# Will this change to a Trainium2 kernel pass its check?

The kernel runs 3 model parts in a row (unet, mamba780, pythia1b) on the 8 cores of one Trainium2 chip. It is written with Tile and Bass and kept as a source tree under src/, which a build step joins into one file. The check builds it, runs it in the instruction-level simulator with the race detector on, and compares the outputs with a reference. The source before the change passes.

## The change

~~~diff
--- a/src/common/exchange.py
+++ b/src/common/exchange.py
@@ -8,10 +8,12 @@
     return k.pool.remote_dma_broadcast_einops(dst, src, remote_sem=arrived, local_sem=local, rearrange=pattern)
 def arrival(k, n, piece):
     return k.sem(f"ag{n % 2}{piece}")
+def sent(k, n):
+    return k.sem(f"agl{n % 2}"), PIECES * (n // 2 + 1)
 def gather160(k, n, buf, wide, fold, cut, sem, value):
     width = wide.shape[1]
     js = width // 128
-    local = k.sem(f"agl{n}")
+    local = k.sem(f"agl{n % 2}")
     def straight(piece, a, b):
         to_all(k, buf[:, 0:8, a:b], wide[:, a:b], "R p t -> S p R t", arrival(k, n, piece), local)
     k.pool.wait_ge(sem, value - 1)
--- a/src/pythia/output.py
+++ b/src/pythia/output.py
@@ -1,4 +1,4 @@
-from src.common.exchange import deal, to_all
+from src.common.exchange import deal, to_rank0
 from src.common.kernel import ALU
 from src.common.stream import issue_by, loaded
 from src.pythia.config import TOK, UP
@@ -37,7 +37,7 @@
     for g in GROUPS:
         deal(k, s["rv"][:, g], s["po"][32 * g : 32 * g + TOK, :], "R (S a) c -> S (R a) c", k.sem("po.r"), k.sem("mg.l"))
 def rows(k, bank):
-    s, pe, v, p = k.sb, k.pe, k.dve, k.pool
+    s, pe, v, n = k.sb, k.pe, k.dve, TOK // 8
     pe.wait_ge(k.sem("po.r"), 64)
     pe.wait_ge(k.sem("w.b"), 32)
     for lhs, rhs in ((s["pick"][0:TOK, 80:112], lambda g: s["rv"][:, g]), (s["ones_bf"][0:2, 0:32], lambda g: s["pbias"][:, 512 * g : 512 * g + 512])):
@@ -47,7 +47,10 @@
     mm.then_inc(k.sem("po.pe"), 1)
     v.wait_ge(k.sem("po.pe"), 2)
     v.tensor_copy(s["y2s"][:], bank[:]).then_inc(k.sem("po.dv"), 1)
-    p.wait_ge(k.sem("po.dv"), 4)
-    for g in GROUPS:
-        to_all(k, s["y2row"][:, 512 * g : 512 * g + 512], s["y2s"][32 * g : 32 * g + TOK // 8, :], "R a c -> S (R a) c", k.sem("po.y"), k.sem("mg.l"))
+    def moves(r):
+        return [(s["y2row"][n * r : n * r + n, 512 * g : 512 * g + 512], s["y2s"][32 * g : 32 * g + n, :]) for g in GROUPS]
+    for eng in (k.pool, k.act):
+        eng.wait_ge(k.sem("po.dv"), 4)
+    issue_by(k.act, k.sem("po.own"), moves(0))
+    to_rank0(k, moves, "po.y")
 
--- a/src/schedule.py
+++ b/src/schedule.py
@@ -1,6 +1,6 @@
 from concourse import mybir
 from src.common import arena, stream
-from src.common.exchange import GAIN, PIECES, arrival, on_rank0_wait, sends_done
+from src.common.exchange import GAIN, arrival, on_rank0_wait, sends_done, sent
 from src.common.kernel import BF
 from src.common.warm import warm
 from src.common.tables import EXP, GELU, SILU, SQRT, load_table
@@ -10,7 +10,7 @@
 from src.unet.config import TAPS
 def after_sends(k, n, *engs):
     for eng in engs:
-        eng.wait_ge(k.sem(f"agl{n}"), PIECES)
+        eng.wait_ge(*sent(k, n))
 def after_gather(k, n, *engs):
     for eng in engs:
         eng.wait_ge(arrival(k, n, "B"), 16 * (n // 2 + 1))
@@ -200,12 +200,13 @@
     rows.stored(k, 1)
     p_output.rows(k, b[0])
     rows.stored(k, 2)
-    k.pool.wait_ge(k.sem("po.y"), 64)
-    for n in range(5):
-        k.pool.wait_ge(k.sem(f"agl{n}"), PIECES)
-    k.pool.wait_ge(k.sem("mg.l"), 16 * 16)
+    k.pool.wait_ge(k.sem("po.own"), 64)
+    on_rank0_wait(k, "po.y", GAIN, "y2.ok")
+    for n in (3, 4):
+        k.pool.wait_ge(*sent(k, n))
+    k.pool.wait_ge(k.sem("mg.l"), 16 * 12)
     k.pool.wait_ge(k.sem("mr.l"), 16 * 3)
-    sends_done(k, 4)
+    sends_done(k, 5)
 def store(k, out, dram):
     with k.tc.If(k.rank(k.sp) == 0):
         k.nc.sync.dma_start(out=out, in_=dram)
@@ -218,7 +219,7 @@
     y1 = [k.nc.dram_tensor(f"y1_rows{j}", [128, 1536], BF) for j in range(3)]
     with arena.section(k, "unet"):
         unet_layer(k)
-    with arena.section(k, "mamba", [("y0.ok", [y0]), *((f"y1.{j}", [y1[j]]) for j in range(3))]):
+    with arena.section(k, "mamba", [("y0.ok", [y0]), *((f"y1.{j}", [y1[j]]) for j in range(3)), ("y2.ok", [])]):
         mamba_stream(k, y0)
         mamba_layer(k, y0)
         pythia_layer(k, y1)
@@ -230,5 +231,5 @@
             store(k, k.outs[0][:, half], y0[:, half])
         for j, i in enumerate(rows.BLOCKS):
             store(k, k.outs[1][128 * i : 128 * i + 128], y1[j][:, :])
-        k.nc.sync.dma_start(out=k.outs[2], in_=k.sb["y2row"][:])
+        store(k, k.outs[2], k.sb["y2row"][:])
 
--- a/src/unet/attention.py
+++ b/src/unet/attention.py
@@ -1,4 +1,4 @@
-from src.common.exchange import PIECES
+from src.common.exchange import sent
 from src.common.kernel import ACT, ALU, AXIS
 from src.common.tables import EXP_LN, load_table
 from src.unet import qkv
@@ -102,7 +102,7 @@
     a.activation(s[rec][:], s[rec][:], ACT.Exp, scale=-1.0).then_inc(ln, 1)
     v.wait_ge(ln, 2 + 2 * i)
     if i == 0:
-        v.wait_ge(k.sem("agl2"), PIECES)
+        v.wait_ge(*sent(k, 2))
     v.tensor_tensor(s[h][:], mixed, s[rec][:], ALU.mult).then_inc(k.sem("un.h"), 1)
 def run(k, act_gap):
     load_table(k, EXP_LN)
--- a/src/unet/conv.py
+++ b/src/unet/conv.py
@@ -1,4 +1,4 @@
-from src.common.exchange import PIECES, arrival, gather160
+from src.common.exchange import arrival, gather160, sent
 from src.common.groupnorm import DVE_STEPS, combine, moments, moments_both
 from src.common.kernel import ACT, ALU, BF
 from src.common.stream import loaded
@@ -33,7 +33,7 @@
 def activate(k, n, src0, src1, func):
     s, a, h = k.sb, k.act, k.sem("un.h")
     if n:
-        a.wait_ge(k.sem(f"agl{n - 1}"), PIECES)
+        a.wait_ge(*sent(k, n - 1))
     a.wait_ge(k.sem("gn.dv"), DVE_STEPS * n + 19)
     a.activation(s["h0"][:], src0, func, bias=s["gn_bi"][:, 0:1], scale=s["gn_sc"][:, 0:1]).then_inc(h, 1)
     a.wait_ge(k.sem("gn.dv"), DVE_STEPS * n + 20)
~~~

## Review

The change merges five local send semaphores into two by parity and moves the y2 rows to a send to rank 0. This read asks how src/common/exchange.py defines to_all, to_rank0, on_rank0_wait, sends_done, GAIN and PIECES.

~~~text
$ cat -n src/common/exchange.py | sed -n '1,80p'
1	from concourse.bass import Dst, RemoteDMATransfer
2	from concourse.replica_groups import get_cc_xor_peer_info
3	from src.common.kernel import CORES
4	PIECES = 64
5	def to_all(k, dst, src, pattern, arrived, local, **sizes):
6	    return k.pool.remote_dma_broadcast_einops(dst, src, remote_sem=arrived, local_sem=local, repeat=pattern, sizes=sizes or None)
7	def deal(k, dst, src, pattern, arrived, local):
8	    return k.pool.remote_dma_broadcast_einops(dst, src, remote_sem=arrived, local_sem=local, rearrange=pattern)
9	def arrival(k, n, piece):
10	    return k.sem(f"ag{n % 2}{piece}")
11	def gather160(k, n, buf, wide, fold, cut, sem, value):
12	    width = wide.shape[1]
13	    js = width // 128
14	    local = k.sem(f"agl{n}")
15	    def straight(piece, a, b):
16	        to_all(k, buf[:, 0:8, a:b], wide[:, a:b], "R p t -> S p R t", arrival(k, n, piece), local)
17	    k.pool.wait_ge(sem, value - 1)
18	    straight("A", 0, cut)
19	    k.pool.wait_ge(sem, value)
20	    for h in range(2):
21	        to_all(k, buf[:, 8 + h, 0:width], fold[h : 32 * js : 2, :], "R (j c) t -> S (R c) (j t)", arrival(k, n, "F"), local, j=js)
22	    straight("B", cut, width)
23	def engines(rank):
24	    mask = get_cc_xor_peer_info(rank, rank).peer_dma_mask
25	    return [e for e in range(16) if mask >> e & 1]
26	GAIN = sum(len(engines(r)) for r in range(1, CORES))
27	def to_rank0(k, moves, sem):
28	    for arm in k.pool.switch_core_id(n=128):
29	        r = arm.logical % CORES
30	        if r == 0:
31	            k.pool.nop()
32	            continue
33	        peer = get_cc_xor_peer_info(arm.logical, r)
34	        assert peer.peer_dma_mask == sum(1 << e for e in engines(r))
35	        pieces = [([src], [Dst(dst, rid=peer.peer_routing_id, pnc=peer.peer_pid, write_sem=k.sem(sem))]) for dst, src in moves(r)]
36	        k.pool.remote_dma_fused([RemoteDMATransfer(dma_engine_mask=peer.peer_dma_mask, pieces=pieces)], local_sem=k.sem("p2p"))
37	def on_rank0_wait(k, sem, value, ready):
38	    for arm in k.pool.switch_core_id(n=128):
39	        if arm.logical % CORES == 0:
40	            k.pool.wait_ge(k.sem(sem), value)
41	        else:
42	            k.pool.nop()
43	    k.pool.nop().then_inc(k.sem(ready), 1)
44	def sends_done(k, calls):
45	    for arm in k.pool.switch_core_id(n=128):
46	        r = arm.logical % CORES
47	        if r:
48	            k.pool.wait_ge(k.sem("p2p"), calls * len(engines(r)))
49	        else:
50	            k.pool.nop()
~~~

exchange.py lines 27 to 36 send one fused transfer per rank to rank 0, with every piece carrying write_sem, and lines 44 to 48 wait on p2p for calls * len(engines(r)). This read asks how src/schedule.py orders the streams.

~~~text
$ cat -n src/schedule.py | sed -n '1,80p'
1	from concourse import mybir
2	from src.common import arena, stream
3	from src.common.exchange import GAIN, PIECES, arrival, on_rank0_wait, sends_done
4	from src.common.kernel import BF
5	from src.common.warm import warm
6	from src.common.tables import EXP, GELU, SILU, SQRT, load_table
7	from src.mamba import conv as m_conv, decay, gate, norm, output as m_output, plan as mamba, prep, proj, rows, ssd
8	from src.pythia import attention as p_attention, ffn, norm as p_norm, output as p_output, plan as pythia, prep as p_prep, qkv as p_qkv
9	from src.unet import attention, conv, load, output, plan as unet
10	from src.unet.config import TAPS
11	def after_sends(k, n, *engs):
12	    for eng in engs:
13	        eng.wait_ge(k.sem(f"agl{n}"), PIECES)
14	def after_gather(k, n, *engs):
15	    for eng in engs:
16	        eng.wait_ge(arrival(k, n, "B"), 16 * (n // 2 + 1))
17	def unet_layer(k):
18	    load.dmas(k)
19	    stream.issue(k, unet.L_C1, unet.taps(k, 1, TAPS[:2]))
20	    q, key = unet.query_key(k, "q"), unet.query_key(k, "k")
21	    load.turn(k)
22	    prep.columns_begin(k)
23	    rows.squares_begin(k)
24	    prep.masks(k)
25	    conv.block1(k)
26	    load.late_dmas(k)
27	    after_gather(k, 0, k.act)
28	    prep.dmas(k)
29	    warm(k, 27, k.ps[7])
30	    conv.convolve1(k)
31	    after_gather(k, 0, k.sp, k.pool)
32	    stream.issue_by(k.pool, k.sem("w.qkv"), pythia.attention(k, "q", 0, 8))
33	    stream.issue(k, unet.L_C2, unet.taps(k, 2, TAPS) + q[:1])
34	    conv.block2(k)
35	    after_sends(k, 1, k.sp, k.act)
36	    stream.issue(k, unet.L_K, key[:1] + q[1:] + key[1:])
37	    stream.issue_by(k.act, k.sem("w.v"), unet.value(k))
38	    stream.issue_by(k.act, k.sem("w.o"), unet.out(k))
39	    warm(k, 25, k.ps[0])
40	    conv.convolve2(k)
41	    after_sends(k, 1, k.pool)
42	    stream.issue_by(k.pool, k.sem("w.qkv"), pythia.attention(k, "q", 8, 16))
43	    conv.block3(k)
44	    after_gather(k, 2, k.sp)
45	    first, later = mamba.loads(k)
46	    stream.issue(k, mamba.L_U, first + pythia.early(k) + later)
47	    after_gather(k, 2, k.pool)
48	    stream.issue_by(k.pool, k.sem("w.dt"), mamba.dt_loads(k))
49	    stream.issue_by(k.pool, k.sem("w.qkv"), pythia.attention(k, "v", 0, 8))
50	    prep.columns(k, k.ps[7])
51	    prep.diagonals(k)
52	    warm(k, 24, k.ps[5])
53	    attention.run(k, p_prep.dmas)
54	    conv.send(k, 3, "gB")
55	    k.pe.wait_ge(k.sem("un.h"), 8)
56	    p_prep.keys(k, range(0, 3), (k.ps[4], k.ps[5]), k.ps[7])
57	    prep.gains(k)
58	    warm(k, 3, k.ps[7])
59	    output.project(k)
60	    prep.late_gains(k)
61	    p_prep.columns(k, k.ps[6])
62	    p_prep.keys(k, range(3, 6), (k.ps[0], k.ps[1]), k.ps[7])
63	def mamba_stream(k, y0):
64	    after_gather(k, 4, k.sp)
65	    stream.issue(k, mamba.L_O, mamba.output_loads(k) + pythia.values(k) + pythia.up(k, 0) + pythia.up(k, 1))
66	    output.own_rows(k, y0)
67	def mamba_layer(k, y0):
68	    b = k.ps
69	    k.pe.wait_ge(k.sem("pk.ac"), 6)
70	    output.turn_rows(k)
71	    norm.squares(k)
72	    proj.first(k, (b[3], b[1], b[2]))
73	    proj.dt(k, b[0])
74	    norm.sums(k, b[7])
75	    proj.channels(k, b[4], 128)
76	    decay.steps(k, b[0])
77	    proj.channels(k, b[5], 256)
78	    decay.cumulate(k, b[0])
79	    decay.fades(k, 0, b[7])
80	    norm.spread(k, b[6])
~~~

This read asks which waits close the pythia layer, and what orders the stores at the end of the kernel.

~~~text
$ cat -n src/schedule.py | sed -n '161,236p'
161	    rows.partial_pe(k, 6, b[2], (k.sem("mg.t"), 4))
162	    rows.copy(k, 6, b[2])
163	    p_norm.variance(k, b[6][:, 336:360])
164	    load_table(k, EXP)
165	    rows.partial_pe(k, 7, b[7], rows.copied(k, 0))
166	    rows.partial_pe(k, 8, b[5], rows.copied(k, 1))
167	    p_norm.affine(k, 0, "ha")
168	    p_norm.affine(k, 1, "hm")
169	    p_output.begin(k)
170	    k.pe.wait_ge(*rows.copied(k, 2))
171	    for i, out in enumerate((b[4][:, 0:48], b[4][:, 48:96], b[6][:, 0:48])):
172	        p_qkv.project(k, i, out)
173	    rows.copy(k, 7, b[7])
174	    rows.copy(k, 8, b[5])
175	    rows.partial_send(k, 2)
176	    on_rank0_wait(k, "un.rows", GAIN, "y0.ok")
177	    k.pe.wait_ge(*rows.copied(k, 3))
178	    p_qkv.finish(k, b[4][:, 0:96], b[6][:, 0:48], b[0])
179	    k.pe.wait_ge(*rows.copied(k, 5))
180	    p_attention.scores(k, b[3], b[1])
181	    p_attention.softmax(k, b[1])
182	    rows.squares_scale(k)
183	    ffn.up(k, b[0], range(0, 4))
184	    k.pe.wait_ge(k.sem("pq.dv"), 3)
185	    p_attention.turn(k, b[3], b[4])
186	    p_attention.mix(k, b[6])
187	    ffn.up(k, b[0], range(4, 8))
188	    load_table(k, GELU)
189	    ffn.gelu(k, b[0])
190	    for j, bank in ((0, b[2]), (1, b[7])):
191	        rows.finish(k, j, bank, rows.copied(k, 8))
192	        rows.send(k, y1[j], j)
193	    p_output.partial(k, b[1])
194	    p_output.send(k, b[1])
195	def last_rows(k, y1):
196	    b = k.ps
197	    rows.finish(k, 2, b[5])
198	    rows.send(k, y1[2], 2)
199	    rows.stored(k, 0)
200	    rows.stored(k, 1)
201	    p_output.rows(k, b[0])
202	    rows.stored(k, 2)
203	    k.pool.wait_ge(k.sem("po.y"), 64)
204	    for n in range(5):
205	        k.pool.wait_ge(k.sem(f"agl{n}"), PIECES)
206	    k.pool.wait_ge(k.sem("mg.l"), 16 * 16)
207	    k.pool.wait_ge(k.sem("mr.l"), 16 * 3)
208	    sends_done(k, 4)
209	def store(k, out, dram):
210	    with k.tc.If(k.rank(k.sp) == 0):
211	        k.nc.sync.dma_start(out=out, in_=dram)
212	def run(k):
213	    arena.place(k, unet.PLAN)
214	    arena.place(k, mamba.PLAN)
215	    arena.place(k, pythia.PLAN)
216	    arena.banks(k)
217	    y0 = k.nc.dram_tensor("y0_rows", [512, 1280], BF)
218	    y1 = [k.nc.dram_tensor(f"y1_rows{j}", [128, 1536], BF) for j in range(3)]
219	    with arena.section(k, "unet"):
220	        unet_layer(k)
221	    with arena.section(k, "mamba", [("y0.ok", [y0]), *((f"y1.{j}", [y1[j]]) for j in range(3))]):
222	        mamba_stream(k, y0)
223	        mamba_layer(k, y0)
224	        pythia_layer(k, y1)
225	        last_rows(k, y1)
226	        p_output.biases(k)
227	        k.sp.wait_ge(*stream.loaded(k, pythia.L_DN1))
228	    with k.tc.manual_schedule(engines={mybir.EngineType.SP}):
229	        for half in (slice(0, 640), slice(640, 1280)):
230	            store(k, k.outs[0][:, half], y0[:, half])
231	        for j, i in enumerate(rows.BLOCKS):
232	            store(k, k.outs[1][128 * i : 128 * i + 128], y1[j][:, :])
233	        k.nc.sync.dma_start(out=k.outs[2], in_=k.sb["y2row"][:])
~~~

src/schedule.py lines 203 to 208 hold the final Pool waits, and lines 229 to 233 the stores. Open hazards: agl parity semaphores reached by another gather, memory read too early by a send, po.y and p2p counts, the Act queue in rows, the y2row bytes, and y2.ok guarding the last store. Which lines touch agl, PIECES, mg.l, p2p, to_rank0, gather160 and the po semaphores?

~~~text
$ grep -rnE 'agl|PIECES|mg\.l|p2p|to_rank0|gather160|"po\.|GAIN|after_sends|after_gather|arrival\(|y2row|y2s' src
src/mamba/norm.py:11:            eng.wait_ge(arrival(k, GATHER, piece), value)
src/mamba/output.py:38:    here, sent = k.sem("mg.r24"), k.sem("mg.l")
src/mamba/rows.py:1:from src.common.exchange import GAIN, deal, on_rank0_wait, to_rank0
src/mamba/rows.py:10:    deal(k, s["rx"][:, :, 0:1280], s["xt"][:, 0:3], "R (S a) i c -> S a i (R c)", k.sem("mr.x"), k.sem("mg.l"))
src/mamba/rows.py:28:        deal(k, k.sb["ssr"][32 * n : 32 * n + ROWS], k.sb["ssq"][:], "R (S a) i -> S a R i", k.sem("mr.s"), k.sem("mg.l"))
src/mamba/rows.py:76:    to_rank0(k, moves, f"mo.rows{j}")
src/mamba/rows.py:79:    on_rank0_wait(k, f"mo.rows{j}", GAIN, f"y1.{j}")
src/pythia/output.py:8:    k.dve.tensor_scalar(k.sb["eye8"][:], k.sb["eye"][:], 0.125, None, ALU.mult).then_inc(k.sem("po.dv"), 1)
src/pythia/output.py:9:    k.dve.memset(k.sb["mixT"][:, :, TOK:32], 0.0).then_inc(k.sem("po.dv"), 1)
src/pythia/output.py:18:    for wait in ((k.sem("po.dv"), 2), (k.sem("pn.ac"), 1), loaded(k, L_PO), (k.sem("pa.dv"), 11)):
src/pythia/output.py:31:    mm.then_inc(k.sem("po.pe"), 1)
src/pythia/output.py:33:    s, v, p, dv = k.sb, k.dve, k.pool, k.sem("po.dv")
src/pythia/output.py:34:    v.wait_ge(k.sem("po.pe"), 1)
src/pythia/output.py:38:        deal(k, s["rv"][:, g], s["po"][32 * g : 32 * g + TOK, :], "R (S a) c -> S (R a) c", k.sem("po.r"), k.sem("mg.l"))
src/pythia/output.py:41:    pe.wait_ge(k.sem("po.r"), 64)
src/pythia/output.py:47:    mm.then_inc(k.sem("po.pe"), 1)
src/pythia/output.py:48:    v.wait_ge(k.sem("po.pe"), 2)
src/pythia/output.py:49:    v.tensor_copy(s["y2s"][:], bank[:]).then_inc(k.sem("po.dv"), 1)
src/pythia/output.py:50:    p.wait_ge(k.sem("po.dv"), 4)
src/pythia/output.py:52:        to_all(k, s["y2row"][:, 512 * g : 512 * g + 512], s["y2s"][32 * g : 32 * g + TOK // 8, :], "R a c -> S (R a) c", k.sem("po.y"), k.sem("mg.l"))
src/pythia/plan.py:12:PLAN += pack("UA", 1280, [("y2row", (TOK, 2048), BF)])
src/pythia/plan.py:19:PLAN += pack("MA", 0, [("rv", (TOK, 4, 512), BF), ("po", (P, 512), BF), ("y2s", (P, 512), BF), ("smx", (TOK, 4), F32)])
src/schedule.py:3:from src.common.exchange import GAIN, PIECES, arrival, on_rank0_wait, sends_done
src/schedule.py:11:def after_sends(k, n, *engs):
src/schedule.py:13:        eng.wait_ge(k.sem(f"agl{n}"), PIECES)
src/schedule.py:14:def after_gather(k, n, *engs):
src/schedule.py:16:        eng.wait_ge(arrival(k, n, "B"), 16 * (n // 2 + 1))
src/schedule.py:27:    after_gather(k, 0, k.act)
src/schedule.py:31:    after_gather(k, 0, k.sp, k.pool)
src/schedule.py:35:    after_sends(k, 1, k.sp, k.act)
src/schedule.py:41:    after_sends(k, 1, k.pool)
src/schedule.py:44:    after_gather(k, 2, k.sp)
src/schedule.py:47:    after_gather(k, 2, k.pool)
src/schedule.py:64:    after_gather(k, 4, k.sp)
src/schedule.py:176:    on_rank0_wait(k, "un.rows", GAIN, "y0.ok")
src/schedule.py:203:    k.pool.wait_ge(k.sem("po.y"), 64)
src/schedule.py:205:        k.pool.wait_ge(k.sem(f"agl{n}"), PIECES)
src/schedule.py:206:    k.pool.wait_ge(k.sem("mg.l"), 16 * 16)
src/schedule.py:233:        k.nc.sync.dma_start(out=k.outs[2], in_=k.sb["y2row"][:])
src/common/project.py:10:    k.pe.wait_ge(arrival(k, n, "A"), value)
(63 lines in all)
~~~

This read asks how src/pythia/output.py writes y2s and sends the rows before the change, and what the bank holds.

~~~text
$ cat -n src/pythia/output.py | sed -n '1,60p'
1	from src.common.exchange import deal, to_all
2	from src.common.kernel import ALU
3	from src.common.stream import issue_by, loaded
4	from src.pythia.config import TOK, UP
5	from src.pythia.plan import L_DN0, L_DN1, L_PO
6	GROUPS = range(4)
7	def begin(k):
8	    k.dve.tensor_scalar(k.sb["eye8"][:], k.sb["eye"][:], 0.125, None, ALU.mult).then_inc(k.sem("po.dv"), 1)
9	    k.dve.memset(k.sb["mixT"][:, :, TOK:32], 0.0).then_inc(k.sem("po.dv"), 1)
10	def biases(k):
11	    k.sp.wait_ge(k.sem("pf.pe"), 1)
12	    issue_by(k.sp, k.sem("w.b"), [(k.sb["pbias"][i : i + 1, :], k.ins[f"pythia1b_{x}"].unsqueeze(0)) for i, x in enumerate(("b_o", "b_down"))])
13	def partial(k, bank):
14	    s, pe = k.sb, k.pe
15	    def add(g, lhs, rhs, a, b, start=False, stop=False):
16	        n = lhs.shape[1]
17	        return pe.matmul(bank[32 * g : 32 * g + n, a:b], lhs, rhs, start=start, stop=stop, skip_group_check=True, tile_position=(0, 32 * g))
18	    for wait in ((k.sem("po.dv"), 2), (k.sem("pn.ac"), 1), loaded(k, L_PO), (k.sem("pa.dv"), 11)):
19	        pe.wait_ge(*wait)
20	    for m in range(2):
21	        for g in GROUPS:
22	            add(g, s["mixT"][:, m], s["pwo"][:, m, 512 * g : 512 * g + 512], 0, 512, start=(m == 0))
23	    for i in range(4):
24	        for g in GROUPS:
25	            add(g, s["xT"][:, 4 * g + i], s["eye8"][:], 128 * i, 128 * i + 128)
26	    for wait in (loaded(k, L_DN0), loaded(k, L_DN1), (k.sem("pf.ac"), 1)):
27	        pe.wait_ge(*wait)
28	    for j in range(UP):
29	        for g in GROUPS:
30	            mm = add(g, s["hid"][:, j], s["wdown"][:, j, 512 * g : 512 * g + 512], 0, 512, stop=(j == UP - 1))
31	    mm.then_inc(k.sem("po.pe"), 1)
32	def send(k, bank):
33	    s, v, p, dv = k.sb, k.dve, k.pool, k.sem("po.dv")
34	    v.wait_ge(k.sem("po.pe"), 1)
35	    v.tensor_copy(s["po"][:], bank[:]).then_inc(dv, 1)
36	    p.wait_ge(dv, 3)
37	    for g in GROUPS:
38	        deal(k, s["rv"][:, g], s["po"][32 * g : 32 * g + TOK, :], "R (S a) c -> S (R a) c", k.sem("po.r"), k.sem("mg.l"))
39	def rows(k, bank):
40	    s, pe, v, p = k.sb, k.pe, k.dve, k.pool
41	    pe.wait_ge(k.sem("po.r"), 64)
42	    pe.wait_ge(k.sem("w.b"), 32)
43	    for lhs, rhs in ((s["pick"][0:TOK, 80:112], lambda g: s["rv"][:, g]), (s["ones_bf"][0:2, 0:32], lambda g: s["pbias"][:, 512 * g : 512 * g + 512])):
44	        for g in GROUPS:
45	            mm = pe.matmul(bank[32 * g : 32 * g + 32, :], lhs, rhs(g), start=(lhs.shape[0] == TOK), stop=(lhs.shape[0] == 2), skip_group_check=True,
46	                           tile_position=(0, 32 * g))
47	    mm.then_inc(k.sem("po.pe"), 1)
48	    v.wait_ge(k.sem("po.pe"), 2)
49	    v.tensor_copy(s["y2s"][:], bank[:]).then_inc(k.sem("po.dv"), 1)
50	    p.wait_ge(k.sem("po.dv"), 4)
51	    for g in GROUPS:
52	        to_all(k, s["y2row"][:, 512 * g : 512 * g + 512], s["y2s"][32 * g : 32 * g + TOK // 8, :], "R a c -> S (R a) c", k.sem("po.y"), k.sem("mg.l"))
~~~

output.py lines 41 to 52 feed y2s from the po.r rows, and plan.py line 12 places y2row at 1280 in UA. The grep was cut at 40 of 63 lines. This read asks how arena.section and its ready list treat the entry with an empty list of tensors.

~~~text
$ cat -n src/common/arena.py | sed -n '1,37p'
1	from contextlib import contextmanager
2	from src.common.kernel import BF, F32, P
3	BASE, END = 16640, 229344
4	SIZES = dict(CONST=8192, UW=33280, UG=23040, UA=19968, MO=9216, PK=49152, MA=27648, MW=29696, YT=7680, SPARE=4832)
5	START, _at = {}, BASE
6	for _name, _size in SIZES.items():
7	    START[_name] = _at
8	    _at += _size
9	assert _at <= END and not any(x % 256 for x in START.values()), START
10	def pack(region, byte, tensors):
11	    rows = []
12	    for name, shape, dtype in tensors:
13	        size = 2 if dtype == BF else 4
14	        for n in shape[1:]:
15	            size *= n
16	        rows.append((name, shape, dtype, region, byte))
17	        byte += (size + 31) // 32 * 32
18	    assert byte <= SIZES[region], (region, name, byte)
19	    return rows
20	def place(k, plan):
21	    for name, shape, dtype, region, byte in plan:
22	        k.sb[name] = k.nc.alloc_sbuf_tensor_at(name, list(shape), dtype, offset=START[region] + byte)
23	def banks(k):
24	    for i in range(8):
25	        k.ps[i] = k.nc.alloc_psum_tensor(f"bank{i}", [P, 512], F32)
26	@contextmanager
27	def section(k, name, ready=(), engines=("pe", "act", "dve", "pool", "sp")):
28	    k.sb.touched, k.ps.touched, done = frozenset(), frozenset(), {}
29	    with k.tc.tile_critical(name=name, done=done):
30	        yield
31	        tiles = [t[:] for t in (*(k.sb[n] for n in sorted(k.sb.touched)), *(k.ps[i] for i in sorted(k.ps.touched)))]
32	        for e in engines:
33	            fin = k.sem(f"{name}.{e}")
34	            getattr(k, e).nop().then_inc(fin, 1)
35	            done[(fin, 1)] = tiles
36	        for sem, tensors in ready:
37	            done[(k.sem(sem), 1)] = [t[:] for t in tensors]
~~~

This read asks how rows.py uses to_rank0 for y1 with its moves, as a pattern to set against the new sends with four pieces.

~~~text
$ cat -n src/mamba/rows.py | sed -n '1,79p'
1	from src.common.exchange import GAIN, deal, on_rank0_wait, to_rank0
2	from src.common.kernel import ALU, AXIS
3	from src.common.roots import by_pool
4	from src.mamba.config import CH, EPS, INNER, ROWS
5	BLOCKS = (2, 1, 0)
6	WHO = "ddadaaaaa"
7	def residual(k):
8	    s, p = k.sb, k.pool
9	    p.wait_ge(k.sem("un.y"), 4)
10	    deal(k, s["rx"][:, :, 0:1280], s["xt"][:, 0:3], "R (S a) i c -> S a i (R c)", k.sem("mr.x"), k.sem("mg.l"))
11	def repeat(k):
12	    k.pool.wait_ge(k.sem("mr.x"), 16)
13	    k.pool.tensor_copy(k.sb["rx"][:, :, 1280:CH], k.sb["rx"][:, :, 0:256]).then_inc(k.sem("mr.dup"), 1)
14	def spread(k, j, bank, *waits):
15	    s, i = k.sb, BLOCKS[j]
16	    for wait in ((k.sem("mr.dup"), 1), *waits):
17	        k.pe.wait_ge(*wait)
18	    for n in range(3):
19	        mm = k.pe.matmul(bank[32 * n : 32 * n + 32, :], s["eye_bf"][0:ROWS, 0:32], s["rx"][:, i, 512 * n : 512 * n + 512], tile_position=(0, 32 * n))
20	    mm.then_inc(k.sem("mr.sp"), 1)
21	    k.act.wait_ge(k.sem("mr.sp"), j + 1)
22	    k.act.copy(s["rxs"][:, i], bank[0:96, :]).then_inc(k.sem("mr.rx"), 1)
23	def squares_begin(k):
24	    k.pool.memset(k.sb["ssr"][:], 1.0)
25	def squares_send(k):
26	    k.pool.wait_ge(k.sem("mg.sq"), 3)
27	    for n in range(3):
28	        deal(k, k.sb["ssr"][32 * n : 32 * n + ROWS], k.sb["ssq"][:], "R (S a) i -> S a R i", k.sem("mr.s"), k.sem("mg.l"))
29	def squares_scale(k):
30	    v, dv, rs = k.dve, k.sem("mr.dv"), k.sb["rs"][:]
31	    v.wait_ge(k.sem("mr.s"), 48)
32	    v.tensor_reduce(rs, k.sb["ssr"][:].rearrange("p r i -> p i r"), AXIS.X, ALU.add).then_inc(dv, 1)
33	    v.wait_ge(dv, 1)
34	    v.tensor_scalar(rs, rs, 1.0 / INNER, EPS, ALU.mult, ALU.add).then_inc(dv, 1)
35	    k.pool.wait_ge(dv, 2)
36	    by_pool(k, rs).then_inc(k.sem("mr.pool"), 1)
37	def copied(k, x):
38	    return k.sem(f"mr.e{WHO[x]}"), WHO[: x + 1].count(WHO[x])
39	def partial_pe(k, x, bank, *waits):
40	    s, pe, i, n = k.sb, k.pe, BLOCKS[x // 3], x % 3
41	    for wait in ((k.sem("mg.t"), 2 + x // 3), *waits):
42	        pe.wait_ge(*wait)
43	    for m in range(3):
44	        mm = pe.matmul(bank[:], s["gT"][:, m, 128 * i : 128 * i + 128], s["wor"][:, m, 512 * n : 512 * n + 512], start=(m == 0), stop=(m == 2))
45	    mm.then_inc(k.sem("mr.pe"), 1)
46	def copy(k, x, bank):
47	    j, n = x // 3, x % 3
48	    eng = {"a": k.act, "d": k.dve}[WHO[x]]
49	    dst = (k.sb["pb"][:, j] if j < 2 else k.sb["pb2"][:])[:, 512 * n : 512 * n + 512]
50	    eng.wait_ge(k.sem("mr.pe"), x + 1)
51	    (eng.copy if WHO[x] == "a" else eng.tensor_copy)(dst, bank[:]).then_inc(copied(k, x)[0], 1)
52	def partial_send(k, j):
53	    k.pool.wait_ge(k.sem("mg.r24"), 64)
54	    for x in range(3 * j, 3 * j + 3):
55	        k.pool.wait_ge(*copied(k, x))
56	    src = k.sb["pb"][:, j] if j < 2 else k.sb["pb2"][:]
57	    deal(k, k.sb["rb"][:, BLOCKS[j]], src, "R (S a) c -> S (R a) c", k.sem(f"mr.r{j}"), k.sem("mr.l"))
58	def finish(k, j, bank, *waits):
59	    s, pe, v, i = k.sb, k.pe, k.dve, BLOCKS[j]
60	    for wait in ((k.sem(f"mr.r{j}"), 16), *waits):
61	        pe.wait_ge(*wait)
62	    for n in range(3):
63	        mm = pe.matmul(bank[32 * n : 32 * n + 32, :], s["pick"][:, 0:32], s["rb"][:, i, 512 * n : 512 * n + 512], tile_position=(0, 32 * n))
64	    mm.then_inc(k.sem("mr.fin"), 1)
65	    for wait in ((k.sem("mr.fin"), j + 1), (k.sem("mr.pool"), 1), (k.sem("mr.rx"), 3)):
66	        v.wait_ge(*wait)
67	    v.scalar_tensor_tensor(s["yb"][0:96, i], bank[0:96, :], s["rs"][:, i : i + 1], s["rxs"][:, i], ALU.mult, ALU.add).then_inc(k.sem("mr.y"), 1)
68	def send(k, dram, j):
69	    out = dram.rearrange("(s a) c -> s a c", s=8)
70	    def moves(r):
71	        return [(out[r, :, 512 * n : 512 * n + 512], k.sb["yb"][32 * n : 32 * n + ROWS, BLOCKS[j]]) for n in range(3)]
72	    k.pool.wait_ge(k.sem("mr.y"), j + 1)
73	    k.act.wait_ge(k.sem("mr.y"), j + 1)
74	    for dst, src in moves(0):
75	        k.act.dma_start(out=dst, in_=src).then_inc(k.sem(f"mo.own{j}"), 16)
76	    to_rank0(k, moves, f"mo.rows{j}")
77	def stored(k, j):
78	    k.pool.wait_ge(k.sem(f"mo.own{j}"), 48)
79	    on_rank0_wait(k, f"mo.rows{j}", GAIN, f"y1.{j}")
~~~

This read asks in which order src/unet/conv.py issues its gathers and what each waits on before it is sent.

~~~text
$ cat -n src/unet/conv.py | sed -n '1,80p'
1	from src.common.exchange import PIECES, arrival, gather160
2	from src.common.groupnorm import DVE_STEPS, combine, moments, moments_both
3	from src.common.kernel import ACT, ALU, BF
4	from src.common.stream import loaded
5	from src.unet.config import B1, B2, BA, CHUNKS, CUT, G1, G2, GA, POS, S1, S2, TAPS, ZERO
6	from src.unet import load
7	from src.unet.plan import L_C1, L_C2
8	def convolve(k, c, w, ready, g, wide, fold, between=None):
9	    pe, cv = k.pe, k.sem("un.cv")
10	    def taps(chunks, a, b, begin, end):
11	        for n, j in enumerate(TAPS):
12	            lo, hi = max(a, 1 - j), min(b, POS + 1 - j)
13	            pe.wait_ge(*ready[n])
14	            for ch in chunks:
15	                mm = pe.matmul(wide[:, lo:hi], w[:, ch, j, 0:128], g[:, ch, lo + j - 1 : hi + j - 1], start=(begin and n + ch == 0),
16	                               stop=(end and n == 2 and ch == 7), skip_group_check=True)
17	        return mm
18	    pe.wait_ge(arrival(k, c, "A"), 16)
19	    taps(range(8), 0, CUT - 1, True, False)
20	    pe.wait_ge(arrival(k, c, "F"), 32)
21	    taps((8, 9), 0, POS, False, False)
22	    pe.wait_ge(arrival(k, c, "B"), 16)
23	    taps(range(8), CUT - 1, POS, False, True).then_inc(cv, 1)
24	    if between:
25	        between(k)
26	    for n, j in enumerate(TAPS):
27	        for ch in range(CHUNKS):
28	            for q in range(4):
29	                lo, hi = max(128 * q, 1 - j), min(128 * q + 128, POS + 1 - j)
30	                mm = pe.matmul(fold[32 * q : 32 * q + 32, lo - 128 * q : hi - 128 * q], w[:, ch, j, 128:160], g[:, ch, lo + j - 1 : hi + j - 1],
31	                               start=(n + ch == 0), stop=(n == 2 and ch == CHUNKS - 1), tile_position=(0, 32 * q))
32	    mm.then_inc(cv, 1)
33	def activate(k, n, src0, src1, func):
34	    s, a, h = k.sb, k.act, k.sem("un.h")
35	    if n:
36	        a.wait_ge(k.sem(f"agl{n - 1}"), PIECES)
37	    a.wait_ge(k.sem("gn.dv"), DVE_STEPS * n + 19)
38	    a.activation(s["h0"][:], src0, func, bias=s["gn_bi"][:, 0:1], scale=s["gn_sc"][:, 0:1]).then_inc(h, 1)
39	    a.wait_ge(k.sem("gn.dv"), DVE_STEPS * n + 20)
40	    a.activation(s["h1"][:], src1, func, bias=s["gn_bi"][:, 1:2], scale=s["gn_sc"][:, 1:2]).then_inc(h, 1)
41	def send(k, n, buf):
42	    gather160(k, n, k.sb[buf], k.sb["h0"][:], k.sb["h1"], CUT, k.sem("un.h"), 2 * n + 2)
43	def block1(k):
44	    s, vec, v, a = k.sb, k.sb["vec"], k.dve, k.act
45	    wide, fold = k.ps[0][:].bitcast(BF)[:, 0:512], k.ps[1][:].bitcast(BF)[:, 0:128]
46	    v.wait_ge(k.sem("in.pe"), 1)
47	    k.pe.wait_ge(k.sem("in.grp"), 1)
48	    moments_both(k, 0, wide, fold)
49	    load.first_vectors(k)
50	    combine(k, 0, vec[:, G1], vec[:, B1], vec[:, ZERO])
51	    a.wait_ge(k.sem("gn.dv"), 2)
52	    a.copy(s["x0"][:], wide)
53	    a.copy(s["x1"][:], fold)
54	    activate(k, 0, wide, fold, ACT.Silu)
55	    send(k, 0, "gA")
56	def convolve1(k):
57	    ready = [loaded(k, L_C1), loaded(k, L_C1 + 1), (k.sem("w.c1"), 48)]
58	    convolve(k, 0, k.sb["wc1"], ready, k.sb["gA"], k.ps[4], k.ps[5], load.vectors)
59	def block2(k):
60	    vec, v, cv = k.sb["vec"], k.dve, k.sem("un.cv")
61	    wide, fold = k.ps[4][:], k.ps[5][:, 0:128]
62	    v.wait_ge(k.sem("in.dv"), 9)
63	    for a, src in enumerate((wide, fold)):
64	        v.wait_ge(cv, 1 + a)
65	        moments(k, 1, a, src, vec[:, S1])
66	    combine(k, 1, vec[:, G2], vec[:, B2], vec[:, S1])
67	    activate(k, 1, wide, fold, ACT.Silu)
68	    send(k, 1, "gB")
69	def convolve2(k):
70	    convolve(k, 1, k.sb["wc2"], [loaded(k, L_C2 + n) for n in range(3)], k.sb["gB"], k.ps[2], k.ps[3])
71	def block3(k):
72	    s, vec, v, cv, dv = k.sb, k.sb["vec"], k.dve, k.sem("un.cv"), k.sem("un.res")
73	    v.wait_ge(k.sem("un.h"), 2)
74	    for a, (out, bank, x) in enumerate((("xn0", k.ps[2][:], "x0"), ("xn1", k.ps[3][:, 0:128], "x1"))):
75	        v.wait_ge(cv, 3 + a)
76	        v.scalar_tensor_tensor(s[out][:], bank, vec[:, S2, a : a + 1], s[x][:], ALU.add, ALU.add).then_inc(dv, 1)
77	        v.wait_ge(dv, 1 + a)
78	        moments(k, 2, a, s[out][:], vec[:, ZERO])
79	    combine(k, 2, vec[:, GA], vec[:, BA], vec[:, ZERO])
80	    activate(k, 2, s["xn0"][:], s["xn1"][:], ACT.Identity)
~~~

deal and to_all share mg.l, and gathers 0, 2, 4 share agl0, which reaches 192; gather 2 waits on un.h from Act after line 36, so the first pair is ordered. This read asks in which order src/unet/attention.py writes h0 and h1 and where the DVE wait on gather 2 stands.

~~~text
$ cat -n src/unet/attention.py | sed -n '60,139p'
60	    a.wait_ge(k.sem("un.st"), 2 + rt if rt < 3 else 6)
61	    for i, b in enumerate(TURNED[rt % 2]):
62	        a.activation(s["pt"][:, i, rt], k.ps[b][:], ACT.Exp).then_inc(ex, 1)
63	def shared(k, pair):
64	    pe, a, s, ex = k.pe, k.act, k.sb, k.sem("un.ex")
65	    pe.wait_ge(ex, 8 if pair == 0 else 10)
66	    for rt in range(2):
67	        for half in range(2):
68	            r = slice(256 * pair + 128 * rt, 256 * pair + 128 * rt + 128)
69	            bank, cols = k.ps[TURNED[pair][half]], slice(256 * rt, 256 * rt + 256)
70	            mm = scores_t(k, bank, cols, 64 * half, s["ks"][:, r], s["qs"][:], s["mrowc"][:])
71	    mm.then_inc(k.sem("un.st"), 1)
72	    a.wait_ge(k.sem("un.st"), 7 + pair)
73	    for half in range(2):
74	        src = k.ps[TURNED[pair][half]][:].rearrange("p (r t) -> p r t", r=2)
75	        a.activation(s["ptc"][:, 2 * pair : 2 * pair + 2, 256 * half : 256 * half + 256], src, ACT.Exp).then_inc(ex, 1)
76	def mix_own(k, rt):
77	    k.pe.wait_ge(k.sem("un.ex"), 2 * rt + 3 if rt < 3 else 10)
78	    if rt == 0:
79	        k.pe.wait_ge(k.sem("un.mx"), 12)
80	    for bank in (0, 1):
81	        for head in range(2):
82	            val = k.sb["ones_bf"][:, 0:64] if bank else k.sb["v0"][:, rt, 64 * head : 64 * head + 64]
83	            mm = k.pe.matmul(k.ps[bank][64 * head : 64 * head + 64, :], val, k.sb["pt"][:, head, rt], start=(rt == 0), stop=(rt == 3),
84	                             tile_position=(0, 64 * head))
85	    if rt == 3:
86	        mm.then_inc(k.sem("un.st"), 1)
87	def mix_shared(k):
88	    k.pe.wait_ge(k.sem("un.ex"), 14)
89	    for rt in range(4):
90	        for bank, val in ((6, k.sb["v0"][:, rt, 128:160]), (7, k.sb["ones_bf"][:, 0:32])):
91	            for j in range(4):
92	                mm = k.pe.matmul(k.ps[bank][32 * j : 32 * j + 32, 0:128], val, k.sb["ptc"][:, rt, 128 * j : 128 * j + 128],
93	                                 start=(rt == 0), stop=(rt == 3), tile_position=(0, 32 * j))
94	    mm.then_inc(k.sem("un.st"), 1)
95	def normalize(k, i):
96	    a, v, s = k.act, k.dve, k.sb
97	    rec, mixed, sums, h = (("rec0", k.ps[0][:], k.ps[1][:], "h0"), ("rec1", k.ps[6][:, 0:128], k.ps[7][:, 0:128], "h1"))[i]
98	    ln = k.sem("un.ln")
99	    a.wait_ge(k.sem("un.st"), 9 + i)
100	    a.activation(s[rec][:], sums, ACT.Ln).then_inc(ln, 1)
101	    a.wait_ge(ln, 1 + 2 * i)
102	    a.activation(s[rec][:], s[rec][:], ACT.Exp, scale=-1.0).then_inc(ln, 1)
103	    v.wait_ge(ln, 2 + 2 * i)
104	    if i == 0:
105	        v.wait_ge(k.sem("agl2"), PIECES)
106	    v.tensor_tensor(s[h][:], mixed, s[rec][:], ALU.mult).then_inc(k.sem("un.h"), 1)
107	def run(k, act_gap):
108	    load_table(k, EXP_LN)
109	    qkv.query_key(k)
110	    qkv.shared_query(k)
111	    qkv.evacuate(k, act_gap)
112	    score(k, 0)
113	    score(k, 1)
114	    qkv.shared_key(k)
115	    score(k, 2)
116	    qkv.value(k, (0, 1))
117	    score(k, 3)
118	    qkv.value(k, (2, 3))
119	    for t in range(4):
120	        maximum(k, t)
121	    qkv.evacuate_value(k)
122	    score(k, 4)
123	    minus_max(k, k.ps[0], ((0, 0, range(4)), (64, 1, range(4))), 8)
124	    k.act.wait_ge(k.sem("un.st"), 1)
125	    k.act.copy(k.sb["mrow"][:], k.ps[0][:]).then_inc(k.sem("un.ex"), 1)
126	    own(k, 0)
127	    own(k, 1)
128	    score(k, 5)
129	    maximum(k, 4)
130	    maximum(k, 5)
131	    own(k, 2)
132	    minus_max(k, k.ps[6], ((0, 2, (0, 1)), (64, 2, (2, 3))), 12)
133	    own(k, 3)
134	    mix_own(k, 0)
135	    mix_own(k, 1)
136	    shared(k, 0)
137	    mix_own(k, 2)
138	    shared(k, 1)
139	    mix_own(k, 3)
~~~

Which tiles of the mamba and unet plans lie in UA and MA, for the bytes of y2row and y2s?

~~~text
$ grep -rnE '"UA"|"MA"|"xt"|"yT"' src
src/mamba/proj.py:5:    y, w = k.sb["yT"], k.sb["wub"]
src/mamba/proj.py:10:    y, w = k.sb["yT"], k.sb["wdt"]
src/mamba/proj.py:16:    whole(k, bank[:, 0:384], lambda ch: k.sb["wub"][:, ch, U + at : U + at + 128], lambda ch: k.sb["yT"][:, ch], k.sem("mj.pe"))
src/mamba/proj.py:18:    y, w = k.sb["yT"], k.sb["wz"]
src/mamba/norm.py:8:    y, sq = k.sb["yT"], k.sb["sq"]
src/mamba/output.py:12:    turn(k, [(dst, s["yT"][:, ch, 384 - LAST : 384]) for ch, dst in enumerate(rows)]).then_inc(k.sem("mo.xp"), 1)
src/mamba/rows.py:10:    deal(k, s["rx"][:, :, 0:1280], s["xt"][:, 0:3], "R (S a) i c -> S a i (R c)", k.sem("mr.x"), k.sem("mg.l"))
src/mamba/plan.py:15:PLAN += pack("MA", 7680, [("rb", (P, 3, CH), BF)])
src/mamba/plan.py:16:PLAN += pack("UA", 6400, [
src/mamba/plan.py:19:PLAN += pack("UA", 19456, [("wcol", (P, 10), BF), ("pick", (P, 112), BF)])
src/mamba/plan.py:20:PLAN += pack("UA", 2560, [("xrow", (LAST, CH), BF), ("xres", (P, 12, LAST), BF)])
src/mamba/plan.py:21:PLAN += pack("MA", 0, [("sq", (P, CHUNKS, 384), BF)])
src/mamba/plan.py:22:PLAN += pack("MA", 0, [("sz", (P, 3, MINE), BF), ("mg", (P, 3, MINE), BF), ("gT", (P, 3, 384), BF), ("sqj", (P, MINE), BF)])
src/mamba/plan.py:23:PLAN += pack("MA", 7680, [("Rb", (P, 384), F32), ("uS", (P, 5, 392), BF), ("valT", (P, 3, 384), BF), ("putT", (P, 384), BF), ("getT", (P, 384), BF)])
src/mamba/plan.py:24:PLAN += pack("MA", 16992, [
src/mamba/plan.py:31:PLAN += pack("MA", 16992, [("rxs", (96, 3, 512), BF)])
src/pythia/plan.py:7:PLAN += pack("MA", 0, [("kp", (P, TOK, HEAD), BF)])
src/pythia/plan.py:12:PLAN += pack("UA", 1280, [("y2row", (TOK, 2048), BF)])
src/pythia/plan.py:13:PLAN += pack("UA", 6400, [
src/pythia/plan.py:19:PLAN += pack("MA", 0, [("rv", (TOK, 4, 512), BF), ("po", (P, 512), BF), ("y2s", (P, 512), BF), ("smx", (TOK, 4), F32)])
src/unet/output.py:15:    gather160(k, 4, s["yT"], s["x0"][:, 0:384], s["x1"], CUT, y, 2)
src/unet/output.py:22:    v.tensor_copy(s["xt"][:, :, 0:128], bank[:, 0:512].rearrange("p (i c) -> p i c", i=4)).then_inc(y, 1)
src/unet/output.py:23:    v.tensor_copy(s["xt"][:, :, 128:160], bank[:, 512:640].rearrange("p (j c) -> p j c", j=4)).then_inc(y, 1)
src/unet/output.py:28:    k.sp.dma_start(out=rows_view(dram)[:, :, 0:MINE], in_=k.sb["xt"][:]).then_inc(k.sem("un.own"), 16)
src/unet/output.py:31:    to_rank0(k, lambda r: [(rows_view(dram)[:, :, MINE * r : MINE * r + MINE], k.sb["xt"][:])], "un.rows")
src/unet/plan.py:7:    ("groups_f", (P, 512), F32, "UA", 14944),
src/unet/plan.py:18:    ("xt", (P, 4, MINE), BF, "UA", 0),
src/unet/plan.py:19:    ("x0", (P, 512), BF, "UA", 1280),
src/unet/plan.py:20:    ("x1", (P, 128), BF, "UA", 2304),
src/unet/plan.py:21:    ("xn0", (P, 512), F32, "UA", 2560),
src/unet/plan.py:22:    ("xn1", (P, 128), F32, "UA", 4608),
src/unet/plan.py:23:    ("h0", (P, 512), BF, "UA", 5120),
src/unet/plan.py:24:    ("h1", (P, 128), BF, "UA", 6144),
src/unet/plan.py:25:    ("vrow", (16, MINE), BF, "UA", 6400),
src/unet/plan.py:26:    ("vrow4", (16, 128), BF, "UA", 6720),
src/unet/plan.py:27:    ("vec", (P, 11, 2), F32, "UA", 6976),
src/unet/plan.py:28:    ("gn_st", (P, 12), F32, "UA", 7072),
src/unet/plan.py:29:    ("gn_mv", (P, 4), F32, "UA", 7136),
src/unet/plan.py:30:    ("gn_gm", (P, 4), F32, "UA", 7168),
src/unet/plan.py:34:    ("gn_sc", (P, 2), F32, "UA", 7200),
(61 lines in all)
~~~

In src, DVE waits on gather 2 at attention.py line 105 before h0 is written, and y2row at UA 1280 lies over x0, x1, xn0 and xn1 in its TOK partitions. This read asks which pieces of mamba/output.py raise mg.l, so that 12 calls of 16 can be checked.

~~~text
$ cat -n src/mamba/output.py | sed -n '1,67p'
1	from src.common.exchange import to_all
2	from src.common.kernel import ALU, AXIS, BF
3	from src.common.roots import by_act
4	from src.common.stream import loaded
5	from src.common.turn import columns, turn
6	from src.mamba.config import EPS, INNER, LAST
7	from src.mamba.plan import L_O
8	def residual_rows(k, bank_a, bank_b):
9	    s, a = k.sb, k.act
10	    wide, fold, x = bank_a[:].bitcast(BF), bank_b[:].bitcast(BF), s["xrow"]
11	    rows = columns(wide[0:LAST], 8) + columns(fold[0:LAST], 2)
12	    turn(k, [(dst, s["yT"][:, ch, 384 - LAST : 384]) for ch, dst in enumerate(rows)]).then_inc(k.sem("mo.xp"), 1)
13	    by = x[:, 0:1280].rearrange("p (r q) -> p r q", q=160)
14	    a.wait_ge(k.sem("mo.xp"), 1)
15	    a.copy(by[:, :, 0:128], wide[0:LAST, 0:1024].rearrange("p (r q) -> p r q", q=128))
16	    for h in range(2):
17	        a.copy(by[:, :, 128 + h : 160 : 2], fold[0:LAST, 128 * h : 128 * h + 128].rearrange("p (r c) -> p r c", r=8)).then_inc(k.sem("mo.x"), 1)
18	    a.wait_ge(k.sem("mo.x"), 2)
19	    a.copy(x[:, 1280:1536], x[:, 0:256]).then_inc(k.sem("mo.x"), 1)
20	def residual_turn(k, bank):
21	    s, pe, a, x = k.sb, k.pe, k.act, k.sb["xrow"]
22	    turned = bank[:].bitcast(BF)[:, 0 : 12 * LAST]
23	    pe.wait_ge(k.sem("mo.x"), 3)
24	    turn(k, zip(columns(turned, 12, LAST), columns(x[:], 12))).then_inc(k.sem("mo.xp"), 1)
25	    a.wait_ge(k.sem("mo.xp"), 2)
26	    a.copy(s["xres"][:].rearrange("p c t -> p (c t)"), turned).then_inc(k.sem("mo.x"), 1)
27	def partial24(k, bank):
28	    s, pe, a, p = k.sb, k.pe, k.act, k.pool
29	    pe.wait_ge(*loaded(k, L_O))
30	    pe.wait_ge(k.sem("mg.t"), 1)
31	    for m in range(3):
32	        for n in range(3):
33	            mm = pe.matmul(bank[32 * n : 32 * n + 32, :], s["gT24"][:, m], s["wor"][:, m, 512 * n : 512 * n + 512], start=(m == 0), stop=(m == 2),
34	                           tile_position=(0, 32 * n))
35	    mm.then_inc(k.sem("mo.pe24"), 1)
36	    a.wait_ge(k.sem("mo.pe24"), 1)
37	    a.copy(s["p24"][:], bank[0:96, :]).then_inc(k.sem("mo.p24"), 1)
38	    here, sent = k.sem("mg.r24"), k.sem("mg.l")
39	    p.wait_ge(k.sem("mg.sq"), 1)
40	    to_all(k, s["ssg24"][:].unsqueeze(2), s["ssq"][128 - LAST : 128, 2:3], "R p i -> S p R i", here, sent)
41	    p.wait_ge(k.sem("mo.p24"), 1)
42	    for n in range(3):
43	        to_all(k, s["r24"][:, :, 512 * n : 512 * n + 512], s["p24"][32 * n : 32 * n + LAST, :], "R (h a) c -> S (R a) h c", here, sent, h=2)
44	def sum24(k, bank):
45	    s, pe, v, dv = k.sb, k.pe, k.dve, k.sem("mo.dv24")
46	    bank_s = bank[:, 12 * LAST : 13 * LAST]
47	    pe.wait_ge(k.sem("mg.r24"), 64)
48	    for ch in range(12):
49	        for h in range(2):
50	            mm = pe.matmul(bank[:, LAST * ch : LAST * ch + LAST], s["r24"][:, h, 128 * ch : 128 * ch + 128], s["pick"][0:96, 32 + 24 * h : 56 + 24 * h],
51	                           start=(h == 0), stop=(h == 1))
52	    mm.then_inc(k.sem("mo.pe24"), 1)
53	    v.wait_ge(k.sem("mg.r24"), 64)
54	    v.tensor_reduce(s["rs24"][:], s["ssg24"][:], AXIS.X, ALU.add).then_inc(dv, 1)
55	    v.wait_ge(dv, 1)
56	    v.tensor_scalar(s["dgs"][:], s["eye"][0:LAST, 0:LAST], s["rs24"][:], None, ALU.mult).then_inc(dv, 1)
57	    pe.wait_ge(dv, 2)
58	    pe.matmul(bank_s, s["ones_f"][0:LAST, :], s["dgs"][:]).then_inc(k.sem("mo.pe24"), 1)
59	    v.wait_ge(k.sem("mo.pe24"), 3)
60	    v.tensor_scalar(s["rsb"][:], bank_s, 1.0 / INNER, EPS, ALU.mult, ALU.add).then_inc(dv, 1)
61	    by_act(k, s["rsb"][:], dv, 3, k.sem("mo.rs"), 1)
62	    v.wait_ge(dv, 4)
63	    y = bank[:, 0 : 12 * LAST].rearrange("p (c t) -> p c t", t=LAST)
64	    v.tensor_tensor(s["xf"][:], y, s["rsb"][:].unsqueeze(1).to_broadcast([128, 12, LAST]), ALU.mult).then_inc(dv, 1)
65	    v.wait_ge(dv, 5)
66	    v.wait_ge(k.sem("mo.x"), 4)
67	    v.tensor_tensor(s["xT"][:, 0:12], s["xf"][:], s["xres"][:], ALU.add).then_inc(dv, 1)
~~~

This read asks what raises un.y before gather 4 in src/unet/output.py, so that its increments of agl0 can be ordered after the DVE wait at attention.py line 105.

~~~text
$ cat -n src/unet/output.py | sed -n '1,31p'
1	from src.common.exchange import gather160, to_rank0
2	from src.common.kernel import ALU, BF
3	from src.common.project import folded, pieces
4	from src.common.turn import columns, turn
5	from src.unet.config import BO, CUT, MINE
6	def project(k):
7	    v, s, o, y, g, w, vec = k.dve, k.sb, k.sem("un.o"), k.sem("un.y"), k.sb["gB"], k.sb["wo"], k.sb["vec"]
8	    k.pe.wait_ge(k.sem("w.o"), 16 * 3)
9	    pieces(k, 3, 32, CUT, 512, [(k.ps[2], lambda ch: w[:, ch, 0:128], lambda ch, a, b: g[:, ch, a:b], o)])
10	    folded(k, k.ps[3], lambda ch: w[:, ch, 128:160], lambda ch, j: g[:, ch, 128 * j : 128 * j + 128], o)
11	    v.wait_ge(o, 1)
12	    v.scalar_tensor_tensor(s["x0"][:], k.ps[2][:], vec[:, BO, 0:1], s["xn0"][:], ALU.add, ALU.add).then_inc(y, 1)
13	    v.wait_ge(o, 2)
14	    v.scalar_tensor_tensor(s["x1"][:], k.ps[3][:, 0:128], vec[:, BO, 1:2], s["xn1"][:], ALU.add, ALU.add).then_inc(y, 1)
15	    gather160(k, 4, s["yT"], s["x0"][:, 0:384], s["x1"], CUT, y, 2)
16	def turn_rows(k):
17	    pe, v, s, o, y = k.pe, k.dve, k.sb, k.sem("un.o"), k.sem("un.y")
18	    bank = k.ps[0][:].bitcast(BF)
19	    pe.wait_ge(y, 2)
20	    turn(k, zip(columns(bank, 5), [*columns(s["x0"][:], 4), s["x1"][:]])).then_inc(o, 1)
21	    v.wait_ge(o, 3)
22	    v.tensor_copy(s["xt"][:, :, 0:128], bank[:, 0:512].rearrange("p (i c) -> p i c", i=4)).then_inc(y, 1)
23	    v.tensor_copy(s["xt"][:, :, 128:160], bank[:, 512:640].rearrange("p (j c) -> p j c", j=4)).then_inc(y, 1)
24	def rows_view(dram):
25	    return dram.rearrange("(i p) c -> p i c", p=128)
26	def own_rows(k, dram):
27	    k.sp.wait_ge(k.sem("un.y"), 4)
28	    k.sp.dma_start(out=rows_view(dram)[:, :, 0:MINE], in_=k.sb["xt"][:]).then_inc(k.sem("un.own"), 16)
29	def send_rows(k, dram):
30	    k.pool.wait_ge(k.sem("un.y"), 4)
31	    to_rank0(k, lambda r: [(rows_view(dram)[:, :, MINE * r : MINE * r + MINE], k.sb["xt"][:])], "un.rows")
~~~

mg.l gets 1 + 3 + 4 + 4 calls, 12 in all; un.y from DVE orders gather 4. How three rows are shared over the engines was not shown and stays open.

## Verdict

1. The change pairs the gather semaphores by parity, sends the y2 rows to rank 0 alone and stores y2 there alone.
2. Parity: gather160 makes four calls of 16, so the targets are 64, 128 and 192. Act waits on gather 0 and gather 1 before it writes h0 (conv.py 36 to 38). Pool waits on gather 1 between its own sends (schedule.py 41). SP waits on it before the K loads. DVE waits on gather 2 (attention.py 105) before it writes h0 and later x0, on which gather 4 waits (unet/output.py 12 to 15).
3. mg.l gets 1 + 3 (rows.py 10, 28), 4 (mamba/output.py 40, 43) and 4 (pythia/output.py 38), so 12 calls. p2p gets 1 + 3 + 1 = 5 calls.
4. po.own gets four DMAs of 16, so 64. po.y uses GAIN as mo.rows does with three pieces (rows.py 71, 79). How three rows are split over the engines stays open, likely harmless.
5. y2row (UA 1280) lies over x0, xn0 and others in its TOK partitions. Its writers followed po.r 64 and po.dv 4 before. The Act copy and the peers' sends follow the same waits, and the row ranges are disjoint. That po.r orders the gather reads of x0 is likely, not shown.
6. The final store waits for y2row through the section's engine keys, and mamba.pool follows po.own and, on rank 0, po.y. Outputs 0 and 1 were already stored by rank 0 alone. The kernel likely passes.

Forecast: passes.

## The check

~~~text
tile_stack_unet_mamba780_pythia1b.py: 39 modules, 1891 lines
Relative error of output 0 in the simulator: 2.766e-03
Relative error of output 1 in the simulator: 4.697e-03
Relative error of output 2 in the simulator: 5.557e-03
1 passed
~~~

## What the pass rests on

The check passed, with relative errors of 2.766e-03, 4.697e-03 and 5.557e-03. The likely core of safety is the wait of rank 0 on po.y, since the peers now write y2row only on rank 0. Does the check fail, and with which message, when that wait goes but y2.ok is still raised?

In last_rows, on_rank0_wait makes Pool on rank 0 wait for po.y at GAIN before it raises y2.ok and later mamba.pool. The final SP store of y2row waits on the engine keys of the section. po.own covers just rows 0 to 2 of y2row; the other 21 rows come from the seven peers. Without the wait, nothing orders their remote writes before the DMA read of the store, so the race detector should report a data race on y2row of rank 0.

~~~diff
--- a/src/schedule.py
+++ b/src/schedule.py
@@ -201,7 +201,7 @@
     p_output.rows(k, b[0])
     rows.stored(k, 2)
     k.pool.wait_ge(k.sem("po.own"), 64)
-    on_rank0_wait(k, "po.y", GAIN, "y2.ok")
+    k.pool.nop().then_inc(k.sem("y2.ok"), 1)
     for n in (3, 4):
         k.pool.wait_ge(*sent(k, n))
     k.pool.wait_ge(k.sem("mg.l"), 16 * 12)
~~~

The build should pass; the run should then fail with a RaceCondition between a remote write of y2row from a peer and the read of y2row by the last store of rank 0.

~~~text
tile_stack_unet_mamba780_pythia1b.py: 39 modules, 1891 lines
E   concourse.bass_interp.WorkerFailure: Worker process crashed during simulation: 1 (exit code 1)
E   Worker 1 raised RuntimeError: Attempt to read data for sbuf tensor timed_kernel/y2row_226 (id: 138) accessed memory that's potentially conflicting with
E     - timed_kernel/x0_108 (debug: Some(OpDebugInfo(OpDebugInfoData { op_name: None, tensorizer_id: None, filename: Some("tile_stack_unet_mamba780_pythia1b.py"), lineno: Some(158), bass_funcname: Some("common_arena__place"), kernel_name: Some("test_tile_stack_unet_mamba780_pythia1b:timed_kernel"), 
E     - timed_kernel/x1_109 (debug: Some(OpDebugInfo(OpDebugInfoData { op_name: None, tensorizer_id: None, filename: Some("tile_stack_unet_mamba780_pythia1b.py"), lineno: Some(158), bass_funcname: Some("common_arena__place"), kernel_name: Some("test_tile_stack_unet_mamba780_pythia1b:timed_kernel"), 
E     - timed_kernel/xrow_175 (debug: Some(OpDebugInfo(OpDebugInfoData { op_name: None, tensorizer_id: None, filename: Some("tile_stack_unet_mamba780_pythia1b.py"), lineno: Some(158), bass_funcname: Some("common_arena__place"), kernel_name: Some("test_tile_stack_unet_mamba780_pythia1b:timed_kernel"), 
E    [len(self.mem_ids) = 166]
E   caused by RuntimeError: in instruction I-5646: OpDebugInfo(OpDebugInfoData { op_name: None, tensorizer_id: None, filename: Some("tile_stack_unet_mamba780_pythia1b.py"), lineno: Some(1859), bass_funcname: Some("schedule__store"), kernel_name: Some("test_tile_stack_unet_mamba780_pythia1b:timed_kernel"), 
1 failed
~~~

## Why

In the changed last_rows of src/schedule.py, Pool on rank 0 waits for po.y at GAIN before it raises y2.ok and, at the section's end, mamba.pool; the last SP store then reads y2row, whose other 21 rows come from the peers. With that wait replaced by a bare increment of y2.ok, worker 1 (core 0) stopped in store: its read of y2row conflicted with x0, x1 and xrow. The runs do not isolate the shared agl semaphores or the waits on po.own, mg.l and p2p.

The verdict was right; the try's forecast slipped at the message, naming a RaceCondition where the check on the bytes' last writer spoke.

The versions in which Pool on rank 0 waited for po.y before the section's end and the store of y2row passed; the one without that wait failed.

Read before the verdict: src/common/exchange.py:1-80, src/schedule.py:1-80, src/schedule.py:161-236, src/pythia/output.py:1-60, src/common/arena.py:1-37, src/mamba/rows.py:1-79, src/unet/conv.py:1-80, src/unet/attention.py:60-139, src/mamba/output.py:1-67, src/unet/output.py:1-31.
